# Will this change to a Trainium2 kernel pass its check?

The kernel runs 4 model parts in a row (lintf, samvit, mingru, tinystar) on the 8 cores of one Trainium2 chip. It is written with Tile and Bass and kept as a source tree under src/, which a build step joins into one file. The check builds it, runs it in the instruction-level simulator with the race detector on, and compares the outputs with a reference. The source before the change passes.

## The change

~~~diff
--- a/src/common/act.py
+++ b/src/common/act.py
@@ -4,8 +4,10 @@
     nc.vector.tensor_scalar(out=low, in0=z, scalar1=0.0, scalar2=None, op0=ALU.min)
     nc.scalar.activation(out=up, in_=low, func=ACT.Exp)
     nc.vector.scalar_tensor_tensor(out=out, in0=z, scalar=0.0, in1=up, op0=ALU.max, op1=ALU.add)
-def twice_silu(env, out, z, turn):
-    nc = env.nc
-    nc.scalar.activation(out=turn, in_=z, func=ACT.Tanh, scale=0.5)
-    nc.vector.scalar_tensor_tensor(out=out, in0=turn, scalar=1.0, in1=z, op0=ALU.add, op1=ALU.mult)
+def gelu(env, out, z):
+    return env.nc.scalar.activation(out=out, in_=z, func=ACT.Gelu_apprx_tanh)
+def half_tanh(env, out, z):
+    return env.nc.scalar.activation(out=out, in_=z, func=ACT.Tanh, scale=0.5)
+def twice_silu_of(env, out, z, turn):
+    return env.nc.vector.scalar_tensor_tensor(out=out, in0=turn, scalar=1.0, in1=z, op0=ALU.add, op1=ALU.mult)
 
--- a/src/common/env.py
+++ b/src/common/env.py
@@ -10,6 +10,7 @@
     const: Any = None
     ex: Any = None
     stream: Any = None
+    pipeline: Any = None
     shared: Any = None
     vectors_used: int = 0
     split: Any = None
--- a/src/common/mm.py
+++ b/src/common/mm.py
@@ -1,10 +1,9 @@
 from src.common.types import ALU
 def contract(env, out, steps, opened=False, last=True):
-    done = []
     for i, (lhs, rhs) in enumerate(steps):
         start, stop = not opened and i == 0, last and i == len(steps) - 1
-        done.append(env.nc.tensor.matmul(out, lhsT=lhs, rhs=rhs, start=start, stop=stop))
-    return done[0]
+        done = env.nc.tensor.matmul(out, lhsT=lhs, rhs=rhs, start=start, stop=stop)
+    return done
 def add_rows(env, out, x, late=False):
     n = x.shape[0]
     env.nc.tensor.matmul(
@@ -25,7 +24,8 @@
         cols = slice((first + i) * 128, (first + i + 1) * 128)
         steps = [(weight[:, k, cols], moving(k)) for k in range(kt)]
         out = ps[:, i, :].rearrange("p (s r) -> p s r", s=halves) if halves > 1 else ps[:, i, :]
-        contract(env, out, steps, opened=True, last=i == blocks - 1)
+        done = contract(env, out, steps, opened=True, last=i == blocks - 1)
+    return done
 def warm(env, bank, n, width=512):
     ps = env.arena.bank(bank, [128, width])
     ident = env.const.ident
--- /dev/null
+++ b/src/common/pipeline.py
@@ -0,0 +1,33 @@
+class Round:
+    def __init__(self, first, work, second):
+        self.first, self.work, self.second = first, work, second
+class Pipeline:
+    def __init__(self, env):
+        self.env = env
+        self.made, self.ready, self.closed, self.inner = (
+            env.tc.alloc_semaphore(name) for name in ("made", "ready", "closed", "inner")
+        )
+    def run(self, rounds, products, works, reads):
+        tc, pe = self.env.tc, self.env.nc.tensor
+        done = {(self.ready, len(rounds)): works + products, (self.closed, 1): works + products + reads}
+        done[(self.made, len(rounds))] = []
+        steps = 0
+        def step(instruction, engine):
+            nonlocal steps
+            steps += 1
+            instruction.then_inc(self.inner, 1)
+            engine.wait_ge(self.inner, steps)
+        with tc.tile_critical(done=done):
+            last = None
+            for j, one in enumerate(rounds):
+                one.first().then_inc(self.made, 1)
+                one.work(lambda engine, n=j + 1: engine.wait_ge(self.made, n), step).then_inc(self.ready, 1)
+                if j:
+                    pe.wait_ge(self.ready, j)
+                    rounds[j - 1].second()
+            pe.wait_ge(self.ready, len(rounds))
+            last = rounds[-1].second()
+            last.then_inc(self.closed, 1)
+            if steps:
+                done[(self.inner, steps)] = []
+
--- a/src/common/types.py
+++ b/src/common/types.py
@@ -17,6 +17,8 @@
 PAIR = "hbm"
 def size_of(dtype):
     return 4 if dtype == F32 else 2
+def whole_of(tiles):
+    return [tile[:] for tile in tiles]
 def whole(handle):
     return handle[tuple(slice(None) for _ in handle.shape)]
 
--- a/src/lintf/mlp.py
+++ b/src/lintf/mlp.py
@@ -1,7 +1,9 @@
+from src.common.act import gelu
 from src.common.mm import add_rows, columns_of, contract, split_rows
 from src.common.norms import layer_norm
+from src.common.pipeline import Round
 from src.common.turn import normed_columns
-from src.common.types import ACT, P
+from src.common.types import P, whole_of
 from src.lintf import config as c
 def open_banks(env, plan):
     plan.ps_up = [env.arena.bank(bank, [P, c.CHUNK, c.ROWS]) for bank in c.BANKS["up"]]
@@ -18,20 +20,24 @@
     open_banks(env, plan)
     plan.x1 = split_rows(env, plan.t, "x1", plan.ps_o[:], 0, c.D)
 def mlp(env, plan):
-    nc = env.nc
     hid = plan.t.tile("hid", [P, c.HT, c.ROWS])
-    def down(j):
-        steps = [(hid[:, j * c.CHUNK + i, :], plan.down[j][:, i, :]) for i in range(c.CHUNK)]
-        contract(env, plan.ps_y[:], steps, opened=True, last=j == len(plan.down) - 1)
-    for j, ps in enumerate(plan.ps_up):
-        columns_of(env, ps, plan.up, lambda k: plan.hm[:, k, :], first=j * c.CHUNK)
-        nc.scalar.activation(out=hid[:, j * c.CHUNK : (j + 1) * c.CHUNK, :], in_=ps[:], func=ACT.Gelu_apprx_tanh)
-        if j:
-            down(j - 1)
-        else:
-            for part in plan.x1:
+    def one(j, ps):
+        blocks = slice(j * c.CHUNK, (j + 1) * c.CHUNK)
+        def first():
+            return columns_of(env, ps, plan.up, lambda k: plan.hm[:, k, :], first=blocks.start)
+        def work(start, _):
+            start(env.nc.scalar)
+            return gelu(env, hid[:, blocks, :], ps[:])
+        def second():
+            for part in () if j else plan.x1:
                 add_rows(env, plan.ps_y[:], part[:])
-    down(len(plan.ps_up) - 1)
+            steps = [(hid[:, blocks.start + i, :], plan.down[j][:, i, :]) for i in range(c.CHUNK)]
+            return contract(env, plan.ps_y[:], steps, opened=True, last=j == len(plan.down) - 1)
+        return Round(first, work, second)
+    reads = [plan.hm, plan.up, *plan.down, *plan.x1, env.const.ident]
+    env.pipeline.run(
+        [one(j, ps) for j, ps in enumerate(plan.ps_up)], whole_of([*plan.ps_up, plan.ps_y]), whole_of([hid]), whole_of(reads)
+    )
 def round_out(env, plan):
     env.nc.scalar.copy(out=env.y0[:], in_=plan.ps_y[:])
 
--- a/src/mingru/gates.py
+++ b/src/mingru/gates.py
@@ -1,4 +1,4 @@
-from src.common.act import twice_silu
+from src.common.act import half_tanh, twice_silu_of
 from src.common.mm import contract
 from src.common.norms import rms_norm
 from src.common.turn import normed_columns
@@ -44,7 +44,9 @@
     nc.vector.tensor_tensor_scan(
         out=plan.trail[:], data0=plan.keep[:], data1=plan.feed[:], initial=0.0, op0=ALU.mult, op1=ALU.add
     )
-    twice_silu(env, plan.side[:], ps["y"][:], t.tile("gate", row, F32)[:])
+    gate = t.tile("gate", row, F32)
+    half_tanh(env, gate[:], ps["y"][:])
+    twice_silu_of(env, plan.side[:], ps["y"][:], gate[:])
 def recur(env, plan):
     slots = env.shared["mg_slots"]
     for first, n, at in c.PARTS:
--- a/src/mingru/mlp.py
+++ b/src/mingru/mlp.py
@@ -1,8 +1,9 @@
-from src.common.act import twice_silu
+from src.common.act import half_tanh, twice_silu_of
 from src.common.mm import add_rows, contract, split_rows
 from src.common.norms import rms_norm
+from src.common.pipeline import Round
 from src.common.turn import normed_columns
-from src.common.types import ALU, F32, P
+from src.common.types import ALU, F32, P, whole_of
 from src.mingru import config as c
 def open_projection(env, plan):
     plan.ps_o = env.arena.bank(c.BANKS["o"], [c.SLOT, c.D])
@@ -19,26 +20,38 @@
     plan.x1 = split_rows(env, t, "x1", plan.ps_o[:], 0, c.D)
     hid = t.tile("hid", [P, c.HT, c.SLOT])
     shape = [P, c.GROUP, c.SLOT]
-    for j in range(c.HT // c.GROUP):
-        both = []
-        for name, weight in (("gate", plan.gate), ("up", plan.up)):
-            ps = env.arena.bank(c.BANKS[name][j], shape)
-            for i in range(c.GROUP):
-                m = j * c.GROUP + i
-                steps = [(weight[:, k, m * P : (m + 1) * P], h[:, k, :]) for k in range(c.KT)]
-                contract(env, ps[:, i, :], steps)
-            both.append(ps)
-        twice = t.tile(f"twice{j}", shape, F32)
-        twice_silu(env, twice[:], both[0][:], t.tile(f"turn{j}", shape, F32)[:])
-        nc.vector.scalar_tensor_tensor(
-            out=hid[:, j * c.GROUP : (j + 1) * c.GROUP, :], in0=twice[:], scalar=0.5, in1=both[1][:],
-            op0=ALU.mult, op1=ALU.mult,
-        )
     y = plan.ps_y = env.arena.bank(c.BANKS["down"], [c.SLOT, c.D])
-    for i, part in enumerate(plan.x1):
-        ident = env.const.ident[0 : c.SLOT, 0 : c.SLOT]
-        nc.tensor.matmul(y[:], lhsT=ident, rhs=part[:], start=i == 0, stop=False)
-    contract(env, y[:], [(hid[:, m, :], plan.down[m // c.GROUP][:, m % c.GROUP, :]) for m in range(c.HT)], opened=True)
+    groups = range(c.HT // c.GROUP)
+    ps = {(n, j): env.arena.bank(c.BANKS[n][j], shape) for j in groups for n in ("gate", "up")}
+    scratch = {(n, j): t.tile(f"{n}{j}", shape, F32) for j in groups for n in ("twice", "turn")}
+    def one(j):
+        def first():
+            for name, weight in (("gate", plan.gate), ("up", plan.up)):
+                for i in range(c.GROUP):
+                    m = j * c.GROUP + i
+                    steps = [(weight[:, k, m * P : (m + 1) * P], h[:, k, :]) for k in range(c.KT)]
+                    done = contract(env, ps[name, j][:, i, :], steps)
+            return done
+        def work(start, step):
+            turn, twice = scratch["turn", j], scratch["twice", j]
+            start(nc.scalar)
+            step(half_tanh(env, turn[:], ps["gate", j][:]), nc.vector)
+            step(twice_silu_of(env, twice[:], ps["gate", j][:], turn[:]), nc.vector)
+            return nc.vector.scalar_tensor_tensor(
+                out=hid[:, j * c.GROUP : (j + 1) * c.GROUP, :], in0=twice[:], scalar=0.5, in1=ps["up", j][:],
+                op0=ALU.mult, op1=ALU.mult,
+            )
+        def second():
+            ident = env.const.ident[0 : c.SLOT, 0 : c.SLOT]
+            for i, part in () if j else enumerate(plan.x1):
+                nc.tensor.matmul(y[:], lhsT=ident, rhs=part[:], start=i == 0, stop=False)
+            steps = [(hid[:, j * c.GROUP + i, :], plan.down[j][:, i, :]) for i in range(c.GROUP)]
+            return contract(env, y[:], steps, opened=True, last=j == groups[-1])
+        return Round(first, work, second)
+    reads = [h, plan.gate, plan.up, *plan.down, *plan.x1, env.const.ident]
+    env.pipeline.run(
+        [one(j) for j in groups], whole_of([*ps.values(), y]), whole_of([hid, *scratch.values()]), whole_of(reads)
+    )
 def round_out(env, plan):
     env.nc.scalar.copy(out=env.y2[:], in_=plan.ps_y[:])
 def send_out(env, plan):
--- a/src/samvit/mlp.py
+++ b/src/samvit/mlp.py
@@ -1,7 +1,9 @@
+from src.common.act import gelu
 from src.common.mm import add_rows, columns_of, contract, split_rows
 from src.common.norms import layer_norm
+from src.common.pipeline import Round
 from src.common.turn import normed_columns
-from src.common.types import ACT, P
+from src.common.types import P, whole_of
 from src.samvit import config as c
 OWN, OTHER = slice(0, c.ROWS), slice(c.ROWS, 2 * c.ROWS)
 def open_pair_sums(env, plan, banks, bias):
@@ -9,10 +11,11 @@
     for ps, (a, _) in zip(out, c.WIDE):
         plan.vec.open_rows(ps[:], bias, a, half=True)
     return out
-def send_sums(env, plan, sums, name, steps_of):
+def send_sums(env, plan, sums, name, steps_of=None):
     sent, plan.got = plan.t.tile("sent_" + name, [P, c.D]), env.shared["sv_" + name]
     for i, (ps, (a, z)) in enumerate(zip(sums, c.WIDE)):
-        contract(env, ps[:], steps_of(a, z), opened=True)
+        if steps_of:
+            contract(env, ps[:], steps_of(a, z), opened=True)
         last = (env.nc.vector.tensor_copy if i else env.nc.scalar.copy)(out=sent[OTHER, a:z], in_=ps[OTHER, :])
     env.ex.swap(plan.got[:], sent[OTHER, :])
     return last
@@ -40,17 +43,27 @@
         plan.vec.open_columns(ps[:], "b_up", j * c.CHUNK)
     plan.ps_y = open_pair_sums(env, plan, c.BANKS["y"], "b_down")
 def mlp(env, plan):
-    nc, t = env.nc, plan.t
-    hid = t.tile("hid", [P, c.HT, P])
-    for j, ps in enumerate(plan.ps_up):
-        columns_of(env, ps, plan.up, lambda k: plan.hm[:, :, k, :], first=j * c.CHUNK, halves=2)
-        nc.scalar.activation(out=hid[:, j * c.CHUNK : (j + 1) * c.CHUNK, :], in_=ps[:], func=ACT.Gelu_apprx_tanh)
-    def steps(a, z):
-        return [(hid[:, m, :], plan.down[m // c.CHUNK][:, m % c.CHUNK, a:z]) for m in range(c.HT)]
-    for ps, (a, z) in zip(plan.ps_y, c.WIDE):
-        for part in plan.x1:
-            add_rows(env, ps[OWN, :], part[:, a:z])
-    return send_sums(env, plan, plan.ps_y, "y", steps)
+    hid = plan.t.tile("hid", [P, c.HT, P])
+    def one(j, ps):
+        blocks = slice(j * c.CHUNK, (j + 1) * c.CHUNK)
+        def first():
+            return columns_of(env, ps, plan.up, lambda k: plan.hm[:, :, k, :], first=blocks.start, halves=2)
+        def work(start, _):
+            start(env.nc.scalar)
+            return gelu(env, hid[:, blocks, :], ps[:])
+        def second():
+            for y, (a, z) in zip(plan.ps_y, c.WIDE):
+                for part in () if j else plan.x1:
+                    add_rows(env, y[OWN, :], part[:, a:z])
+                steps = [(hid[:, blocks.start + i, :], plan.down[j][:, i, a:z]) for i in range(c.CHUNK)]
+                done = contract(env, y[:], steps, opened=True, last=j == c.CHUNKS - 1)
+            return done
+        return Round(first, work, second)
+    reads = [plan.hm, plan.up, *plan.down, *plan.x1, env.const.ident]
+    env.pipeline.run(
+        [one(j, ps) for j, ps in enumerate(plan.ps_up)], whole_of([*plan.ps_up, *plan.ps_y]), whole_of([hid]), whole_of(reads)
+    )
+    return send_sums(env, plan, plan.ps_y, "y")
 def finish(env, plan):
     for ps, (a, z) in zip(plan.ps_y, c.WIDE):
         add_rows(env, ps[OWN, :], plan.got[:, a:z], late=True)
--- a/src/schedule.py
+++ b/src/schedule.py
@@ -3,6 +3,7 @@
 from src.common.handover import Handover
 from src.common.mm import warm
 from src.common.order import by_hand, load_table
+from src.common.pipeline import Pipeline
 from src.common.stream import Stream
 from src.common.types import ACT, P
 from src.lintf import config as lf
@@ -59,7 +60,7 @@
     env.split = {}
     with by_hand(env), env.tc.collective(replica_groups=GROUP, shared_outs=env.shared.remote(), sems=SLOTS) as cc:
         env.ex = Exchange(env, cc)
-        env.stream = Stream(env, 8)
+        env.stream, env.pipeline = Stream(env, 8), Pipeline(env)
         a, b, g, d = Lintf(env), Samvit(env), Mingru(env), Tinystar(env)
         lintf(env, a, b, g, d)
         samvit(env, a, b, g, d)
--- a/src/tinystar/mlp.py
+++ b/src/tinystar/mlp.py
@@ -1,7 +1,9 @@
+from src.common.act import gelu
 from src.common.mm import add_rows, contract
 from src.common.norms import layer_norm
+from src.common.pipeline import Round
 from src.common.turn import normed_columns
-from src.common.types import ACT, ALU, F32, P
+from src.common.types import ALU, F32, P, whole_of
 from src.tinystar import config as c
 def open_projection(env, plan):
     plan.ps_o = [env.arena.bank(bank, [c.ROWS, z - a]) for bank, (a, z) in zip(c.BANKS["o"], c.WIDE)]
@@ -26,18 +28,27 @@
     for first, ps in parts:
         env.nc.scalar.copy(out=plan.x1[:, first : first + ps.shape[1]], in_=ps)
 def mlp(env, plan):
-    nc, t, w, ps = env.nc, plan.t, plan.weights, plan.ps_up
-    for m in range(c.HT):
-        cols = slice(m * P, (m + 1) * P)
-        out = ps[:, m, :].rearrange("p (r t) -> p r t", t=c.ROWS)
-        steps = [(w["w_up"][:, k, cols], plan.hm[:, :, k * c.ROWS : (k + 1) * c.ROWS]) for k in range(c.KT)]
-        contract(env, out, steps, opened=True, last=m == c.HT - 1)
-    hid = t.tile("hid", [P, c.HT, c.TOTAL])
-    nc.scalar.activation(out=hid[:], in_=ps[:], func=ACT.Gelu_apprx_tanh)
-    part = t.tile("part", [c.TOTAL, c.D])
-    for i, (a, z) in enumerate(c.WIDE):
-        ps = env.arena.bank(c.BANKS["part"][i], [c.TOTAL, z - a])
-        contract(env, ps[:], [(hid[:, m, :], w["w_down"][:, m, a:z]) for m in range(c.HT)])
+    nc, t, w, up = env.nc, plan.t, plan.weights, plan.ps_up
+    hid, part = t.tile("hid", [P, c.HT, c.TOTAL]), t.tile("part", [c.TOTAL, c.D])
+    sums = [env.arena.bank(bank, [c.TOTAL, z - a]) for bank, (a, z) in zip(c.BANKS["part"], c.WIDE)]
+    def first():
+        for m in range(c.HT):
+            cols = slice(m * P, (m + 1) * P)
+            out = up[:, m, :].rearrange("p (r t) -> p r t", t=c.ROWS)
+            steps = [(w["w_up"][:, k, cols], plan.hm[:, :, k * c.ROWS : (k + 1) * c.ROWS]) for k in range(c.KT)]
+            done = contract(env, out, steps, opened=True, last=m == c.HT - 1)
+        return done
+    def work(start, _):
+        start(nc.scalar)
+        return gelu(env, hid[:], up[:])
+    def second():
+        for ps, (a, z) in zip(sums, c.WIDE):
+            done = contract(env, ps[:], [(hid[:, m, :], w["w_down"][:, m, a:z]) for m in range(c.HT)])
+        return done
+    env.pipeline.run(
+        [Round(first, work, second)], whole_of([up, *sums]), whole_of([hid]), whole_of([plan.hm, w["w_up"], w["w_down"]])
+    )
+    for i, (ps, (a, z)) in enumerate(zip(sums, c.WIDE)):
         (nc.vector.tensor_copy if i else nc.scalar.copy)(out=part[:, a:z], in_=ps[:])
     plan.parts = env.shared["ts_parts"]
     env.ex.scatter_all(plan.parts[:], part[:], "R (S t) f -> S (R t) f")
~~~

## Review

The change puts four MLPs into hand-ordered critical sections with semaphores made, ready, closed and inner. The first question is where tile_critical, alloc_semaphore, wait_ge and then_inc are already used in src/.

~~~text
$ grep -rnE 'tile_critical|alloc_semaphore|wait_ge|then_inc|by_hand|sem_clear' src
src/schedule.py:5:from src.common.order import by_hand, load_table
src/schedule.py:60:    with by_hand(env), env.tc.collective(replica_groups=GROUP, shared_outs=env.shared.remote(), sems=SLOTS) as cc:
src/common/stream.py:8:        self.ring = [env.tc.alloc_semaphore(f"stream{i}") for i in range(ring)]
src/common/stream.py:12:        vectors = tc.alloc_semaphore(f"vectors{self.sections}")
src/common/stream.py:14:        with tc.tile_critical(done=done) as section:
src/common/stream.py:17:                    queue.dma_start(out=dst, in_=src).then_inc(vectors, 16)
src/common/stream.py:23:                    queue.wait_ge(self.ring[slot], counts[slot])
src/common/stream.py:24:                queue.dma_start(out=dst, in_=src, max_dma_last_dim=RUN).then_inc(self.ring[slot], 16)
src/common/order.py:4:def by_hand(env):
~~~

The grep over src/ showed a tile_critical with done= at src/common/stream.py line 14. The question is where the libraries define tile_critical and its done argument.

~~~text
$ grep -rnE 'tile_critical|def alloc_semaphore' lib/concourse
(library or docs, not printed)
~~~

That is the one existing tile_critical there, and the grep over src/ also showed by_hand at src/common/order.py line 4. The library grep pointed to tile_rust.pyi lines 734 and 849. What does tile_critical demand with done?

~~~text
$ cat -n lib/concourse/tile_rust.pyi | sed -n '845,924p'
(library or docs, not printed)
~~~

The stub lines showed the signature alone, with done as a map from (semaphore, value) to access patterns, and did not show its rules. Where in docs/ are the section rules and the done argument described?

~~~text
$ grep -rnE 'done=|tile_critical' docs
(library or docs, not printed)
~~~

The grep over src/ had shown the existing section opening at src/common/stream.py line 14, with waits and increments at lines 17 to 24. How does that section fill done and count its reused semaphores across sections?

~~~text
$ cat -n src/common/stream.py | sed -n '1,45p'
1	from src.common.arena import KB, bytes_of
2	from src.common.order import follow
3	SMALL = 48 * KB
4	RUN = 1536
5	class Stream:
6	    def __init__(self, env, ring):
7	        self.env, self.n, self.sections = env, 0, 0
8	        self.ring = [env.tc.alloc_semaphore(f"stream{i}") for i in range(ring)]
9	    def run(self, loads, after=None, queue=None):
10	        tc, queue = self.env.tc, queue or self.env.nc.sync
11	        done, counts, small, together = {}, [0] * len(self.ring), 0, []
12	        vectors = tc.alloc_semaphore(f"vectors{self.sections}")
13	        self.sections += 1
14	        with tc.tile_critical(done=done) as section:
15	            for tile, dst, src in loads:
16	                if size_of_load(dst) < SMALL:
17	                    queue.dma_start(out=dst, in_=src).then_inc(vectors, 16)
18	                    small += 16
19	                    together.append(tile)
20	                    continue
21	                slot = self.n % len(self.ring)
22	                if counts[slot]:
23	                    queue.wait_ge(self.ring[slot], counts[slot])
24	                queue.dma_start(out=dst, in_=src, max_dma_last_dim=RUN).then_inc(self.ring[slot], 16)
25	                counts[slot] += 16
26	                done.setdefault((self.ring[slot], counts[slot]), []).append(tile)
27	                self.n += 1
28	            if small:
29	                done[(vectors, small)] = together
30	        if after is not None:
31	            follow(self.env, section, after)
32	def size_of_load(dst):
33	    return dst.shape[0] * bytes_of(dst.shape, dst.dtype)
34	def by_rows(weight):
35	    return weight.rearrange("(k p) n -> p k n", p=128)
36	def by_runs(weight):
37	    return weight.rearrange("(p k) n -> p k n", p=128)
38	def pieces(tile, src, count=1):
39	    kt = tile.shape[1]
40	    step = -(-kt // count)
41	    parts = [slice(k, min(k + step, kt)) for k in range(0, kt, step)]
42	    return [(tile[:], tile[:, k, :], src[:, k, :]) for k in parts]
~~~

The docs grep pointed to 02-tile.md lines 118 to 160 for critical sections; stream.py lines 11 to 29 fill done inside the body, so late filling is in use already, and counts restart at zero per section with shared ring semaphores. Which ordering does Tile provide with done= and which remains the kernel's, for listed and unlisted tiles?

~~~text
$ cat -n docs/trainium-docs/programming-models/02-tile.md | sed -n '116,178p'
(library or docs, not printed)
~~~

By 02-tile.md, Tile adds no waits between the instructions of a body, and the kernel orders them against each other (lines 118 and 169). With done=, Tile keeps counting a listed semaphore over the sections until the context closes: each of the body's own wait_ge calls on it is raised by what had been counted when the section began, and increments are held back until the section before has reached its full count (line 157). Increments from other cores are not held back (line 174). Hazard one: in mingru, Scalar's half_tanh of round 1 and Vector's twice_silu_of of round 0 both raise inner, so Vector's wait for 2 may pass on the wrong increment. Hazards two to four: banks opened early, a missing done tile, and a changed engine order. How many mingru groups are there, and which banks?

~~~text
$ cat -n src/mingru/config.py | sed -n '1,45p'
1	from src.common.types import ALL
2	PREFIX = "mingru_"
3	ROWS, BLOCK, BLOCKS = 320, 64, 5
4	D, KT = 512, 4
5	CHANNELS = 1024
6	NEXT, REST, FIRST_NEXT = 12, 28, 224
7	REST_AT, SLOT = 32, 60
8	PARTS = ((FIRST_NEXT, NEXT, 0), (0, REST, REST_AT))
9	HID, HT, GROUP = 1536, 12, 6
10	EPS, SHIFT = 1e-6, 1.5
11	SHARDS = {
12	    PREFIX + "w_y": (None, ALL), PREFIX + "w_u": (None, ALL), PREFIX + "w_f": (None, ALL),
13	    PREFIX + "b_u": (ALL,), PREFIX + "b_f": (ALL,),
14	}
15	VECTORS = dict(rows=("b_u", "b_f", "b_o"), runs=(("g_a", 1), ("g_m", 1)))
16	BANKS = dict(vec=3, turn_a=(3, 7), f=4, u=5, y=6, o=6, turn_m=(2, 3), gate=(4, 0), up=(5, 1), down=6)
~~~

The change opens every bank and scratch tile of the mingru MLP before the section. How does the arena place a bank and a tile?

~~~text
$ cat -n src/common/arena.py | sed -n '1,80p'
1	from src.common.types import BF16, F32, P, size_of
2	KB = 1024
3	BANK = 2 * KB
4	BANKS = 8
5	ALIGN = 32
6	LIMIT = 207 * KB
7	SIZES = (
8	    ("const", 3 * KB),
9	    ("vectors", 3 * KB),
10	    ("work", 24 * KB),
11	    ("shared", 30 * KB),
12	    ("cache", 26912),
13	    ("weights_a", 48 * KB),
14	    ("weights_b", 54 * KB + 512),
15	    ("weights_c", 16 * KB + 512),
16	)
17	def _zones():
18	    zones, at = {}, 0
19	    for name, size in SIZES:
20	        zones[name] = (at, size)
21	        at += size
22	    assert at <= LIMIT, at
23	    return zones
24	ZONES = _zones()
25	def bytes_of(shape, dtype):
26	    n = size_of(dtype)
27	    for extent in shape[1:]:
28	        n *= extent
29	    return n
30	class Tenant:
31	    def __init__(self, arena, zone, name):
32	        self.arena, self.zone, self.name = arena, zone, name
33	        self.start, self.size = ZONES[zone]
34	        self.used = 0
35	    def tile(self, name, shape, dtype=BF16):
36	        at = self.used
37	        self.used += -(-bytes_of(shape, dtype) // ALIGN) * ALIGN
38	        assert self.used <= self.size, f"{self.zone}: {self.name}.{name} ends at {self.used} of {self.size}"
39	        return self.arena.sbuf.tile(list(shape), dtype, name=f"{self.name}_{name}", offset=self.start + at)
40	class Arena:
41	    def __init__(self, sbuf, psum):
42	        self.sbuf, self.psum = sbuf, psum
43	        self._serial = 0
44	    def tenant(self, zone, name):
45	        return Tenant(self, zone, name)
46	    def bank(self, first, shape, dtype=F32):
47	        assert shape[0] <= P and first * BANK + bytes_of(shape, dtype) <= BANKS * BANK, (first, shape)
48	        self._serial += 1
49	        return self.psum.tile(list(shape), dtype, name=f"bank{first}_{self._serial}", offset=first * BANK)
~~~

The grep over src/ pointed to by_hand at src/common/order.py line 4, and stream.py line 2 imports follow from there. How is an instruction order imposed, and does it depend on instruction counts that the change alters?

~~~text
$ cat -n src/common/order.py | sed -n '1,60p'
1	from concourse import mybir
2	from src.common.types import ACTE, DVE, PE, POOL, SP
3	WAIT = mybir.DependencyInfo(mybir.DependencyClass.Sync, mybir.DependencyReason.DATA)
4	def by_hand(env):
5	    return env.tc.manual_schedule(engines={PE, DVE, ACTE, POOL, SP})
6	def load_table(env, func):
7	    s = env.const.scratch
8	    env.nc.scalar.activation(out=s[0:1, :], in_=s[0:1, :], func=func)
9	def follow(env, later, earlier):
10	    env.tc.add_manual_dep(later, earlier.ins.name, WAIT, reason="order by hand")
~~~

Config lines 9 and 16 give 12 / 6 = 2 mingru rounds on banks 4, 5 and 0, 1, with down on 6. arena.py line 49 makes each bank a Tile tile at a fixed offset; order.py line 5 fixes the engine order by trace, without a count. Does the library's detector report a wait that several unordered increments can meet?

~~~text
$ grep -rnE '[Ss]emaphore race|race detector|SemaphoreRace|semaphore_race' docs
(library or docs, not printed)
~~~

order.py line 5 puts PE, DVE, ACTE, POOL and SP under a manual schedule, so traced order decides what stands ahead on each engine. Where do the MLP sections of lintf and samvit stand among the stream loads?

~~~text
$ cat -n src/schedule.py | sed -n '58,137p'
58	    hand_over(env)
59	    env.split = {}
60	    with by_hand(env), env.tc.collective(replica_groups=GROUP, shared_outs=env.shared.remote(), sems=SLOTS) as cc:
61	        env.ex = Exchange(env, cc)
62	        env.stream = Stream(env, 8)
63	        a, b, g, d = Lintf(env), Samvit(env), Mingru(env), Tinystar(env)
64	        lintf(env, a, b, g, d)
65	        samvit(env, a, b, g, d)
66	def lintf(env, a, b, g, d):
67	    nc, stream = env.nc, env.stream
68	    a.first.clear()
69	    a.load_x(env)
70	    stream.run(a.first.loads)
71	    stream.run(a.attention_loads(env, ("w_k", "w_v", "w_q", "w_o")) + a.up_loads(env))
72	    env.const = Consts(env, ts.ROWS)
73	    for p in (a, b, d):
74	        p.vec.clear()
75	    load_table(env, ACT.Exp)
76	    stream.run(a.vec.loads + b.vec.loads)
77	    a.clear(env)
78	    warm(env, 6, 8)
79	    a.first.widen()
80	    lf_qkv.normed(env, a)
81	    lf_qkv.open_banks(env, a)
82	    lf_qkv.keys_values(env, a)
83	    lf_state.part(env, a)
84	    lf_state.scatter(env, a)
85	    env.const.later(env)
86	    g.vec.clear()
87	    warm(env, 3, 8)
88	    sent = lf_state.gather(env, a)
89	    stream.run(a.down_loads(env), after=sent)
90	    b.load_bias(env)
91	    stream.run(b.attention_loads(env))
92	    stream.run(g.vec.loads + d.vec.loads, queue=nc.scalar)
93	    lf_qkv.queries(env, a)
94	    lf_mix.open_bank(env, a)
95	    lf_state.spread(env, a)
96	    lf_mix.mix(env, a)
97	    lf_mix.project(env, a)
98	    load_table(env, ACT.Gelu_apprx_tanh)
99	    a.vec.widen()
100	    warm(env, 6, 8)
101	    lf_mlp.normed(env, a)
102	    lf_mlp.mlp(env, a)
103	def samvit(env, a, b, g, d):
104	    stream = env.stream
105	    g.place_weights(env)
106	    b.vec.turn(sv.BANKS["vec"])
107	    last = sv_qkv.normed(env, b, a.ps_y[0 : sv.ROWS, :])
108	    lf_mlp.round_out(env, a)
109	    down, small, mlp = b.down_loads(env), g.loads(env), g.mlp_loads(env)
110	    stream.run(b.up_loads(env) + down[:3] + d.cache_loads(env, "k_past"), after=last)
111	    load_table(env, ACT.Exp)
112	    sv_qkv.open_banks(env, b)
113	    sv_attn.open_scores(env, b)
114	    warm(env, 3, 6)
115	    sv_qkv.heads(env, b)
116	    sv_attn.scores(env, b)
117	    sv_attn.weights(env, b)
118	    sv_mlp.open_projection(env, b)
119	    sv_attn.mix(env, b)
120	    last = sv_mlp.project(env, b)
121	    d.place_last(env)
122	    stream.run(small[:-2], after=last)
123	    load_table(env, ACT.Gelu_apprx_tanh)
124	    last = sv_mlp.share_normed(env, b)
125	    stream.run(down[3:] + small[-2:] + mlp[:1], after=last)
126	    sv_mlp.open_banks(env, b)
127	    warm(env, 3, 8)
128	    sv_mlp.mlp(env, b)
129	    sv_mlp.finish(env, b)
130	    mingru(env, a, b, g, d, mlp)
131	def mingru(env, a, b, g, d, mlp):
132	    stream = env.stream
133	    g.vec.turn(mg.BANKS["vec"])
134	    g.vec.widen()
135	    mg_gates.share_rows(env, g, b.ps_y[0][0 : mg.BLOCK, :])
136	    sv_mlp.round_out(env, b)
137	    mg_gates.hand_rows(env, g)
~~~

The docs grep pointed to 02-psum.md line 206: two unordered engines in one bank and quadrant are reported. It showed no line on waits met by several increments, so that rule stays unread. schedule.py lines 89 to 102 trace lintf's down load before its MLP. Do the banks of lintf, samvit and tinystar overlap for the tiles the new rounds hold open together?

~~~text
$ grep -rnE 'BANKS = |^ *(up|part|y|o|down)=|CHUNK|ROWS, |TOTAL|HID' src
src/tinystar/config.py:3:ROWS, TOTAL = 12, 96
src/tinystar/config.py:7:PAST, MAIN, CHUNKS, REST = 704, 5, 6, 64
src/tinystar/config.py:11:HID, HT = 384, 3
src/tinystar/config.py:22:BANKS = dict(
src/tinystar/config.py:24:    up=3, part=(4, 5), y=(6, 0),
src/tinystar/mlp.py:7:    plan.ps_o = [env.arena.bank(bank, [c.ROWS, z - a]) for bank, (a, z) in zip(c.BANKS["o"], c.WIDE)]
src/tinystar/mlp.py:10:        add_rows(env, ps[:], env.y2[0 : c.ROWS, a % c.SRC : a % c.SRC + z - a])
src/tinystar/mlp.py:16:    plan.ps_up = env.arena.bank(c.BANKS["up"], [P, c.HT, c.TOTAL])
src/tinystar/mlp.py:25:    plan.x1 = plan.t.tile("x1", [c.ROWS, c.D], F32)
src/tinystar/mlp.py:35:    hid = t.tile("hid", [P, c.HT, c.TOTAL])
src/tinystar/mlp.py:37:    part = t.tile("part", [c.TOTAL, c.D])
src/tinystar/mlp.py:39:        ps = env.arena.bank(c.BANKS["part"][i], [c.TOTAL, z - a])
src/tinystar/mlp.py:45:    plan.y = plan.t.tile("y", [c.ROWS, c.D])
src/tinystar/mlp.py:46:    plan.ps_y = [env.arena.bank(bank, [c.ROWS, z - a]) for bank, (a, z) in zip(c.BANKS["y"], c.WIDE)]
src/tinystar/mlp.py:54:    env.ex.to_root("ts", [(lambda r: rows[r * c.ROWS : (r + 1) * c.ROWS, :], plan.y[:])])
src/tinystar/attn.py:16:    plan.pt = t.tile("pt", [P, c.CHUNKS, c.DUOS * c.LANES])
src/tinystar/attn.py:28:        turned = env.arena.bank(c.BANKS["pt"][i], [P, c.CHUNKS, rows], BF16)
src/tinystar/attn.py:29:        for j in range(c.CHUNKS):
src/tinystar/attn.py:33:        last = c.CHUNKS - 1
src/tinystar/attn.py:42:        for j in range(c.CHUNKS):
src/tinystar/plan.py:12:            self.main[name] = cache.tile(name, [P, c.ROWS, c.MAIN, c.E])
src/tinystar/plan.py:13:            self.rest[name] = cache.tile(name + "_rest", [c.REST + 1, c.ROWS, c.E])
src/tinystar/plan.py:18:            "w_v": first.tile("w_v", [P, c.KT, c.E]), "w_up": first.tile("w_up", [P, c.KT, c.HID]),
src/tinystar/cache.py:15:    plan.v = env.arena.tenant("cache", "ts_v").tile("v", [P, c.MAIN, c.ROWS, c.E])
src/tinystar/qkv.py:9:    plan.ps_q = [env.arena.bank(bank, [c.ROWS, z - a]) for bank, (a, z) in zip(c.BANKS["q"], c.WIDE)]
src/tinystar/qkv.py:21:    key, val = plan.ps_new[:, 0 : c.ROWS], plan.ps_new[0 : c.ROWS, P : P + c.E]
src/tinystar/qkv.py:29:    value = t.tile("value", [c.ROWS, c.E])
src/tinystar/qkv.py:34:    twice = t.tile("q_rows", [c.ROWS, c.HEADS, 2, c.E])
src/tinystar/qkv.py:44:        nc.tensor.transpose(ps[:, h, :], src, env.const.ident[0 : c.ROWS, 0 : c.ROWS])
src/samvit/config.py:3:POSITIONS, ROWS, WINDOW = 512, 64, 128
src/samvit/config.py:9:HID, HT, CHUNK, CHUNKS = 1536, 12, 4, 3
src/samvit/config.py:20:BANKS = dict(
src/samvit/mlp.py:6:OWN, OTHER = slice(0, c.ROWS), slice(c.ROWS, 2 * c.ROWS)
src/samvit/mlp.py:38:    plan.ps_up = [env.arena.bank(bank, [P, c.CHUNK, P]) for bank in c.BANKS["up"]]
src/samvit/mlp.py:40:        plan.vec.open_columns(ps[:], "b_up", j * c.CHUNK)
src/samvit/mlp.py:46:        columns_of(env, ps, plan.up, lambda k: plan.hm[:, :, k, :], first=j * c.CHUNK, halves=2)
src/samvit/mlp.py:47:        nc.scalar.activation(out=hid[:, j * c.CHUNK : (j + 1) * c.CHUNK, :], in_=ps[:], func=ACT.Gelu_apprx_tanh)
src/samvit/mlp.py:49:        return [(hid[:, m, :], plan.down[m // c.CHUNK][:, m % c.CHUNK, a:z]) for m in range(c.HT)]
src/samvit/mlp.py:62:    env.ex.to_root("sv", [(lambda r: rows[r * c.ROWS : (r + 1) * c.ROWS, :], env.y1[:])])
src/samvit/plan.py:14:        self.up = self.w.tile("up", [P, c.KT, c.HID])
(79 lines in all)
~~~

The grep gave tinystar up=3 and part=(4, 5), each separate; the printed lines do not hold the bank lists of lintf and samvit, which stay open. Inner stays the heaviest hazard: mingru has two rounds, and Vector's wait for 2 can be met by half_tanh of rounds 0 and 1. Does the check report that wait?

## Verdict

1. The change moves four MLPs into tile_critical sections with done=. Before, Tile added the waits between engines in these MLPs; now the kernel orders the instructions of each body against each other (02-tile.md lines 118 and 169).
2. Mingru: src/mingru/config.py line 9 gives 12 / 6 = 2 rounds. In the diff, half_tanh on Scalar and twice_silu_of on Vector both increment inner. Round 0 makes Vector wait for 1 and then 2.
3. Scalar's half_tanh of round 1 waits for made >= 2. PE raises made to 2 after first() of round 1, before it waits for ready >= 1. Nothing orders that half_tanh behind Vector's round 0. The wait for inner >= 2 can thus be met by two half_tanh increments, while twice_silu_of of round 0 has not finished writing twice0, which the next Vector instruction reads. This should fire as a semaphore race. The waits for 3 and 4 need every increment traced before them.
4. Within a section, made, ready and closed each have one incrementing engine; across sections ready has two, Scalar and, in mingru, Vector. All three are listed in done, and lines 147 and 157 cover reuse between sections. Line 147 lets the body add keys and tiles to done on condition that the dict is created anew directly ahead of its section, and run does so on each call.
5. Banks: mingru 4, 5, 0, 1 and 6 are distinct, each group 6 * 60 * 4 = 1440 bytes of 2048. Tinystar 3, 4 and 5 are distinct if up fits: 3 * 96 * 4 = 1152. The lintf and samvit bank lists were not read and stay open.
6. Deadlock: the wait_ge calls written for PE in each body are for the work of rounds whose made increment it has already issued, so these calls form no cycle. Stream orders outside were read in part, so this stays open with low weight.

Forecast: semaphore race.

## The check

~~~text
tile_stack_lintf_samvit_mingru_tinystar.py: 40 modules, 1606 lines
E   concourse.bass_interp.WorkerRaceCondition: Worker process crashed during simulation: 1 (exit code 1), 2 (exit code 1), 3 (exit code 1), 4 (exit code 1), 5 (exit code 1), 6 (exit code 1), 7 (exit code 1), 8 (exit code 1)
E   Worker 1 raised bass_rust.SemaphoreRace: Activation (I-5519) increments semaphore 129:inner from 2 to 3 and is not ordered after DVE (I-5469)'s wait for it >= 2, which can be met by DVE (I-5467) (incremented it to 2) and also by this update: on hardware the wait may pass after either.
E   (The other workers' errors are in this exception's `raised`, and on stderr.)
1 failed
~~~

## Finding the cause

The check named inner: the wait for 2 on DVE can be met by I-5467 or by an Activation increment, which answers the question with yes. This patch splits inner into one semaphore for each engine that incremented it. Does the changed kernel pass with scalar and vector counts kept apart?

The check names semaphore inner: an Activation increment (I-5519) is not ordered after the DVE wait for inner >= 2 (I-5469), which the increment of DVE I-5467 is meant to meet. In src/mingru/mlp.py work() calls step for half_tanh on Scalar and for twice_silu_of on Vector, and step in src/common/pipeline.py, as the change adds it, counts both on self.inner. Round 1's half_tanh waits for made >= 2, and PE raises made to 2 before it waits for ready, so that increment can come while Vector of round 0 has not finished twice_silu_of. Two Scalar increments then make 2. One counter shared by two engines, added in the change's step, sets it off; one counter for each incrementing engine should cure it.

~~~diff
--- a/src/common/pipeline.py
+++ b/src/common/pipeline.py
@@ -4,19 +4,17 @@
 class Pipeline:
     def __init__(self, env):
         self.env = env
-        self.made, self.ready, self.closed, self.inner = (
-            env.tc.alloc_semaphore(name) for name in ("made", "ready", "closed", "inner")
-        )
+        self.made, self.ready, self.closed = (env.tc.alloc_semaphore(name) for name in ("made", "ready", "closed"))
+        self.inner = {name: env.tc.alloc_semaphore(f"inner_{name}") for name in ("scalar", "vector")}
     def run(self, rounds, products, works, reads):
         tc, pe = self.env.tc, self.env.nc.tensor
         done = {(self.ready, len(rounds)): works + products, (self.closed, 1): works + products + reads}
         done[(self.made, len(rounds))] = []
-        steps = 0
-        def step(instruction, engine):
-            nonlocal steps
-            steps += 1
-            instruction.then_inc(self.inner, 1)
-            engine.wait_ge(self.inner, steps)
+        steps = dict.fromkeys(self.inner, 0)
+        def step(instruction, source, engine):
+            steps[source] += 1
+            instruction.then_inc(self.inner[source], 1)
+            engine.wait_ge(self.inner[source], steps[source])
         with tc.tile_critical(done=done):
             last = None
             for j, one in enumerate(rounds):
@@ -28,6 +26,7 @@
             pe.wait_ge(self.ready, len(rounds))
             last = rounds[-1].second()
             last.then_inc(self.closed, 1)
-            if steps:
-                done[(self.inner, steps)] = []
+            for source, count in steps.items():
+                if count:
+                    done[(self.inner[source], count)] = []
 
--- a/src/mingru/mlp.py
+++ b/src/mingru/mlp.py
@@ -35,8 +35,8 @@
         def work(start, step):
             turn, twice = scratch["turn", j], scratch["twice", j]
             start(nc.scalar)
-            step(half_tanh(env, turn[:], ps["gate", j][:]), nc.vector)
-            step(twice_silu_of(env, twice[:], ps["gate", j][:], turn[:]), nc.vector)
+            step(half_tanh(env, turn[:], ps["gate", j][:]), "scalar", nc.vector)
+            step(twice_silu_of(env, twice[:], ps["gate", j][:], turn[:]), "vector", nc.vector)
             return nc.vector.scalar_tensor_tensor(
                 out=hid[:, j * c.GROUP : (j + 1) * c.GROUP, :], in0=twice[:], scalar=0.5, in1=ps["up", j][:],
                 op0=ALU.mult, op1=ALU.mult,
~~~

The kernel likely passes: inner_scalar is raised by Scalar alone and inner_vector by Vector alone, so each wait in mingru can be met only by the increments traced before it. The rounds keep their overlap. Bank sharing in lintf and samvit was not read, so a report from there remains possible.

~~~text
tile_stack_lintf_samvit_mingru_tinystar.py: 40 modules, 1605 lines
Relative error of output 0 in the simulator: 2.725e-03
Relative error of output 1 in the simulator: 3.810e-03
Relative error of output 2 in the simulator: 4.899e-03
Relative error of output 3 in the simulator: 5.425e-03
1 passed
~~~

The fix was run again with one part left out at a time (lines of the changed kernel):
- src/common/pipeline.py:7: needed; without it: E   TypeError: 'bass_rust.SemaphoreHandle' object is not iterable
- src/common/pipeline.py:14: needed; without it: E   AttributeError: 'int' object has no attribute 'items'
- src/common/pipeline.py:31: needed; without it: E   TypeError: unhashable type: 'dict'
- src/mingru/mlp.py:38: needed; without it: E   TypeError: common_pipeline__Pipeline.run.<locals>.step() missing 1 required positional argument: 'engine'

## Why

In src/mingru/mlp.py, half_tanh on Scalar and twice_silu_of on Vector both incremented semaphore inner through step in src/common/pipeline.py. Vector's wait for inner >= 2 in round 0 was meant for its own twice_silu_of. Scalar's half_tanh of round 1 waited for made >= 2, which PE could raise before it waited for ready, so the two half_tanh increments could make the 2 instead. The check reported a SemaphoreRace on inner at a DVE wait for 2, naming an Activation increment as not ordered after it. With inner_scalar and inner_vector counted apart and the rounds otherwise unchanged, the check passed.

In these runs, a wait failed where another engine's later-traced, unordered increment could stand in for the awaited one, and the waits on inner_scalar and inner_vector held where each semaphore took its increments from one engine.

Read before the verdict: lib/concourse/tile_rust.pyi:845-924, src/common/stream.py:1-45, docs/trainium-docs/programming-models/02-tile.md:116-178, src/mingru/config.py:1-45, src/common/arena.py:1-80, src/common/order.py:1-60, src/schedule.py:58-137.
